# Will this change to a Trainium2 kernel pass its check?

The kernel runs 3 model parts in a row (f5, fnetb, gmlpl) on the 8 cores of one Trainium2 chip. It is written with Tile and Bass and kept as a source tree under src/, which a build step joins into one file. The check builds it, runs it in the instruction-level simulator with the race detector on, and compares the outputs with a reference. The source before the change passes.

## The change

~~~diff
--- a/src/common/consts.py
+++ b/src/common/consts.py
@@ -3,7 +3,7 @@
 from src.common.stream import BIAS_BYTES
 PLAN = [
     ("twice_f", 1024, "start", "end"), ("ident", 256, "start", "end"), ("ones", 1024, "start", "end"),
-    ("ones_f", 512, "start", "end"), ("minus_half", 32, "start", "end"), ("fold_f", 256, "start", "end"),
+    ("ones_f", 512, "start", "end"), ("zeros", 1024, "start", "end"), ("minus_half", 32, "start", "end"), ("fold_f", 256, "start", "end"),
     ("fold", 128, "start", "end"), ("bias_rows", BIAS_BYTES, "start", "end"),
 ]
 class Consts:
@@ -18,6 +18,8 @@
         nc.vector.tensor_copy(self.ident[:], self.twice_f[:, 0:128])
         self.ones = env.sb("ones", [128, 512])
         nc.vector.memset(self.ones[:], 1.0)
+        self.zeros = env.sb("zeros", [128, 512])
+        nc.gpsimd.memset(self.zeros[:], 0.0)
         self.ones_f = env.sb("ones_f", [128, 128], F32)
         nc.vector.memset(self.ones_f[:], 1.0)
         self.minus_half = env.sb("minus_half", [128, 8], F32)
--- a/src/common/norms.py
+++ b/src/common/norms.py
@@ -1,11 +1,14 @@
 from src.common.env import ALU, F32
-def stats(env, src, groups, tag, ps_bank):
+from src.common.warm import warm
+def stats(env, src, groups, tag, ps_bank, keep_warm=0, warm_bank=7):
     nc, n = env.nc, 128 // groups
     every = env.sb(f"{tag}_ev", [128, 6 * groups], F32)
     nc.vector.bn_stats(every[:, 0:6], src)
     ps = env.ps(f"{tag}_ps", ps_bank, (128, 6 * (groups - 1)))
     for s in range(1, groups):
         nc.tensor.matmul(ps[:, 6 * s - 6:6 * s], env.consts.twice_f[:, s * n:s * n + 128], every[:, 0:6], start=True, stop=True)
+    if keep_warm:
+        warm(env, keep_warm, warm_bank)
     nc.vector.tensor_copy(every[:, 6:], ps[:])
     mv = env.sb(f"{tag}_mv", [128, 2], F32)
     nc.vector.bn_aggr(mv[:], every[:])
--- a/src/common/warm.py
+++ b/src/common/warm.py
@@ -1,5 +1,5 @@
 def warm(env, n, bank, size=512):
-    ps = env.ps("warm", bank)
+    ps, zeros = env.ps("warm", bank), env.consts.zeros
     for _ in range(n):
-        env.nc.tensor.matmul(ps[:, 0:size], env.consts.ident[:], env.consts.ones[:, 0:size], start=True, stop=True)
+        env.nc.tensor.matmul(ps[:, 0:size], zeros[:, 0:128], zeros[:, 0:size], start=True, stop=True)
 
--- a/src/f5/attention.py
+++ b/src/f5/attention.py
@@ -1,59 +1,62 @@
 from concourse import mybir
 from src.common.env import ACT, ALU, F32
 from src.f5 import config as C
-TILES = [(g, q) for g in range(3) for q in range(2)]
-def cols(tile):
-    g, q = tile
+UNITS = [(h, g) for g in (1, 2, 0) for h in range(2)]
+def cols(g, q):
     return slice(256 * g + q, 256 * g + 256, 2)
-def maximum(env, q, k, h, j, neg):
+def maxima(env, unit, q_a, k_a, neg):
+    nc, (h, g) = env.nc, UNITS[unit]
+    for q in range(2):
+        ps = env.ps("s_ps", 2 * q, (128, 2, 512))
+        for u in range(2):
+            nc.tensor.matmul(ps[:, u, 0:384], q_a[h][:, cols(g, q)], k_a[h][:, 384 * u:384 * u + 384], start=True, stop=True)
+        nc.vector.tensor_reduce(neg[:, 2 * unit + q:2 * unit + q + 1], ps[:, :, 0:384], mybir.AxisListType.XY, ALU.max, negate=True)
+def append(env, unit, neg, q_a):
+    nc, (h, g) = env.nc, UNITS[unit]
+    ps = env.ps("m_ps", 6, (1, 2, 128))
+    for q in range(2):
+        nc.tensor.matmul(ps[:, q, :], neg[:, 2 * unit + q:2 * unit + q + 1], env.consts.ident[:], start=True, stop=True)
+    nc.scalar.copy(q_a[h][64:65, 256 * g:256 * g + 256].rearrange("a (p q) -> a q p", q=2), ps[:])
+def weights(env, unit, q_a, k_a, p):
+    nc, (h, g) = env.nc, UNITS[unit]
+    for i in range(0, 6, 2):
+        ps = env.ps("e_ps", 4 + (3 * unit + i // 2) % 2, (128, 2, 256))
+        for j in range(2):
+            nc.tensor.matmul(ps[:, j, :], k_a[h][:, 128 * (i + j):128 * (i + j) + 128], q_a[h][:, 256 * g:256 * g + 256], start=True, stop=True)
+        nc.scalar.activation(p[h][:, i:i + 2, 256 * g:256 * g + 256], ps[:], ACT.Exp, scale=0.125)
+def product(env, unit, ps, p, v):
+    h, g = UNITS[unit]
+    for q in range(2):
+        for i in range(6):
+            env.nc.tensor.matmul(ps[:, q, h, :], p[h][:, i, cols(g, q)], v[:, i, h, :], start=i == 0, stop=i == 5)
+def finish(env, ps, out):
     nc = env.nc
-    ps = env.ps("s_ps", 2 * (j % 2), (128, 2, 512))
-    for u in range(2):
-        nc.tensor.matmul(ps[:, u, 0:384], q[h][:, cols(TILES[j])], k[h][:, 384 * u:384 * u + 384], start=True, stop=True)
-    nc.vector.tensor_reduce(neg[:, 6 * h + j:6 * h + j + 1], ps[:, :, 0:384], mybir.AxisListType.XY, ALU.max, negate=True)
-def append_maxima(env, neg, h, q_a):
-    nc = env.nc
-    ps = env.ps("m_ps", 4 + 2 * h, (128, 2, 512))
-    for j in range(6):
-        nc.tensor.matmul(ps[0:1, j // 4, 128 * (j % 4):128 * (j % 4) + 128], neg[:, 6 * h + j:6 * h + j + 1], env.consts.ident[:], start=True, stop=True)
-    row = q_a[64:65, :].rearrange("a (g p q) -> a g q p", g=3, q=2)
-    nc.vector.tensor_copy(row[:, 0:2], ps[0:1, 0, :].rearrange("a (g q p) -> a g q p", g=2, q=2))
-    nc.scalar.copy(row[:, 2], ps[0:1, 1, 0:256].rearrange("a (q p) -> a q p", q=2))
-def weights(env, q_a, k_a, h, i, p):
-    nc = env.nc
-    ps = env.ps("e_ps", 4 + 2 * ((i + h) % 2), (128, 2, 512))
-    for u in range(2):
-        nc.tensor.matmul(ps[:, u, 0:384], k_a[:, 128 * i:128 * i + 128], q_a[:, 384 * u:384 * u + 384], start=True, stop=True)
-    nc.scalar.activation(p[:, i, :].rearrange("p (u t) -> p u t", u=2), ps[:, :, 0:384], ACT.Exp, scale=0.125)
-def product(env, ps, p, v, h, j):
-    for i in range(6):
-        env.nc.tensor.matmul(ps[:, j % 2, h, :], p[:, i, cols(TILES[j])], v[:, i, h, :], start=i == 0, stop=i == 5)
-def finish(env, ps, c_v, out, j):
-    nc = env.nc
-    rec = env.sb("rec", [128, 2], F32)
-    nc.vector.reciprocal(rec[:], ps[:, j % 2, :, 64])
-    for h in range(2):
-        nc.vector.scalar_tensor_tensor(out[:, 64 * h:64 * h + 64], ps[:, j % 2, h, 0:64], rec[:, h:h + 1], c_v[:, 64 * h:64 * h + 64], ALU.mult, ALU.add)
-def run(env, q, k, v, c_v):
+    rec = env.sb("rec", [128, 2, 2, 1], F32)
+    nc.vector.reciprocal(rec[:], ps[:, :, :, 64:65])
+    nc.vector.tensor_tensor(out.rearrange("p q (h e) -> p q h e", h=2), ps[:, :, :, 0:64], rec[:].to_broadcast([128, 2, 2, 64]), ALU.mult)
+def run(env, q_a, k_a, v, value_steps):
     neg = env.sb("neg_m", [128, 12])
     p = [env.sb(f"p{h}", [128, 6, C.T]) for h in range(2)]
-    for j in range(6):
-        maximum(env, q, k, 0, j, neg)
-    append_maxima(env, neg, 0, q[0])
-    for i in range(6):
-        weights(env, q[0], k[0], 0, i, p[0])
-        maximum(env, q, k, 1, i, neg)
-    append_maxima(env, neg, 1, q[1])
-    ps = {a: env.ps(f"mix_ps{a}", a, (128, 2, 2, 65)) for a in range(3)}
-    for i, j in enumerate((2, 3, 4, 5, 0, 1)):
-        weights(env, q[1], k[1], 1, i, p[1])
-        product(env, ps[j // 2], p[0], v, 0, j)
     out = {g.name: env.sb(f"mix_{g.name}", [128, g.slots, 128]) for g in (C.LATE, C.EARLY)}
-    for a in (1, 2, 0):
-        for j in (2 * a, 2 * a + 1):
-            product(env, ps[a], p[1], v, 1, j)
-        for j in (2 * a, 2 * a + 1):
-            finish(env, ps[a], c_v, out["late"][:, j - 2, :] if a else out["early"][:, j, :], j)
-        if a != 1:
-            yield out["late" if a else "early"]
+    slots = {1: out["late"][:, 0:2], 2: out["late"][:, 2:4], 0: out["early"][:, 0:2]}
+    maxima(env, 0, q_a, k_a, neg)
+    ps = None
+    for unit in range(7):
+        if value_steps:
+            value_steps.pop(0)()
+        if unit < 6:
+            append(env, unit, neg, q_a)
+        if unit < 5:
+            maxima(env, unit + 1, q_a, k_a, neg)
+        if unit < 6:
+            weights(env, unit, q_a, k_a, p)
+        if unit >= 1:
+            h, g = UNITS[unit - 1]
+            if h == 0:
+                ps = env.ps("mix_ps", 7, (128, 2, 2, 65))
+            product(env, unit - 1, ps, p, v)
+            if h == 1:
+                finish(env, ps, slots[g])
+                if g != 1:
+                    yield out["late" if g else "early"]
 
--- a/src/f5/block.py
+++ b/src/f5/block.py
@@ -44,7 +44,7 @@
     tmp, x1 = env.fp(f"tmp_{name}", [128, W]), env.fp(f"x1_{name}", [128, W])
     nc.vector.tensor_tensor(tmp[:], ps[:, 0:W], gate_a[:], ALU.mult)
     nc.vector.tensor_tensor(x1[:], tmp[:], xb[:], ALU.add)
-    mv = norms.stats(env, x1[:], group.G, f"ln_{name}", banks[0])
+    mv = norms.stats(env, x1[:], group.G, f"ln_{name}", banks[0], 5 if group is C.LATE else 0)
     norms.rstd(env, mv[:, 1:2], mv[:, 1:2], C.EPS)
     h = env.sb(f"h_{name}", [128, W])
     nc.vector.tensor_scalar(h[:], x1[:], mv[:, 0:1], mv[:, 1:2], ALU.subtract, ALU.mult)
--- a/src/f5/config.py
+++ b/src/f5/config.py
@@ -34,17 +34,17 @@
     ("mod1", 32, "f5_qkv", "f5_qkv"), ("mod0", 32, "f5_qkv", "f5_qkv"),
     ("xhat0", 2048, "f5_mod", "f5_qkv"), ("xhat1", 2048, "f5_mod", "f5_qkv"), ("x_st0", 64, "f5_mod", "f5_qkv"),
     ("x_st1", 64, "f5_mod", "f5_qkv"), ("x_mv0", 32, "f5_mod", "f5_qkv"), ("x_mv1", 32, "f5_mod", "f5_qkv"),
-    ("xT", 12288, "f5_mod", "f5_qkv"),
-    ("wqkv", 6144, "start", "f5_qkv"), ("wqkv_m", 6144, "f5_front", "f5_qkv"), ("bqkv", 768, "start", "f5_qkv"),
-    ("c_row", 1536, "f5_qkv", "f5_qkv"), ("c_col", 32, "f5_qkv", "f5_qkv"), ("c_v", 512, "f5_qkv", "f5_att"),
+    ("xT", 12288, "f5_mod", "f5_att"),
+    ("wqkv", 6144, "start", "f5_qkv"), ("wqkv_m", 6144, "f5_front", "f5_att"), ("bqkv", 768, "start", "f5_qkv"),
+    ("c_row", 1024, "f5_qkv", "f5_qkv"), ("c_col", 32, "f5_qkv", "f5_qkv"), ("c_v", 256, "f5_qkv", "f5_att"),
     ("cs", 768, "start", "f5_front"), ("csT", 1536, "f5_front", "f5_front"), ("rope", 768, "f5_front", "f5_qkv"),
     ("rope_f", 1536, "start", "f5_front"), ("cosT", 1536, "f5_front", "f5_qkv"), ("sinT", 1536, "f5_front", "f5_qkv"),
     ("q_b", 1536, "f5_qkv", "f5_qkv"), ("k_b", 1536, "f5_qkv", "f5_qkv"),
     ("rope_c0", 768, "f5_qkv", "f5_qkv"), ("rope_c1", 768, "f5_qkv", "f5_qkv"),
     ("rope_s0", 768, "f5_qkv", "f5_qkv"), ("rope_s1", 768, "f5_qkv", "f5_qkv"),
-    ("q_a0", 1536, "f5_qkv", "f5_att"), ("q_a1", 1536, "f5_qkv", "f5_att"),
-    ("k_a0", 1536, "f5_qkv", "f5_att"), ("k_a1", 1536, "f5_qkv", "f5_att"),
-    ("v_a", 1568, "f5_qkv", "f5_att"), ("neg_m", 32, "f5_att", "f5_att"),
+    ("q_a0", 1536, "f5_front", "f5_att"), ("q_a1", 1536, "f5_front", "f5_att"),
+    ("k_a0", 1536, "f5_front", "f5_att"), ("k_a1", 1536, "f5_front", "f5_att"),
+    ("v_a", 1568, "f5_front", "f5_att"), ("neg_m", 32, "f5_att", "f5_att"),
     ("p0", 9216, "f5_att", "f5_att"), ("p1", 9216, "f5_att", "f5_att"), ("rec", 64, "f5_att", "f5_att"),
     ("y_late_all", 6144, "start", "fn1_mix"), ("y_late_end", 2048, "fn1_mix", "gm_in"), ("y_early_all", 4096, "fn1_mix", "gm_in"),
 ]
@@ -55,7 +55,7 @@
              (f"mix_{_n}", 256 * _g.slots, "f5_att", "f5_out"), (f"got_{_n}", 256 * _g.slots, "start", "f5_out"),
              (f"mixT_{_n}", 16 * _g.rows, "f5_out", "f5_out"), (f"xb_{_n}", 4 * _w, "f5_out", _b), (f"tmp_{_n}", 4 * _w, "f5_out", _b),
              (f"x1_{_n}", 4 * _w, "f5_out", _b), (f"h_{_n}", 2 * _w, "f5_out", _b), (f"hT_{_n}", 2 * _w, "f5_out", _b),
-             (f"y_{_n}", 2048, "f5_ffn", "fn1_mix")]
+             (f"y_{_n}", 2048, "f5_ffn", "gm_in")]
     PLAN += norms.plan(f"ln_{_n}", _g.G, "f5_out", _b) + ffn.plan(_n, 2 * _w, "f5_out", _b)
 for _w in WEIGHTS:
     PLAN += _w.plan()
--- a/src/f5/front.py
+++ b/src/f5/front.py
@@ -21,6 +21,7 @@
 def run(env, x):
     xT = env.sb("xT", [128, 8, C.T])
     mv = statistics(env, x, 0)
+    yield
     for i in range(6):
         ahead = statistics(env, x, i + 1) if i < 5 else None
         turn(env, x, i, mv, xT)
--- a/src/f5/layer.py
+++ b/src/f5/layer.py
@@ -12,32 +12,37 @@
 def head(env, ex):
     w = env.w
     env.enter("f5_mod")
+    stage = front.run(env, w["x"])
+    next(stage)
     sc = modulation.silu(env, w["mod"][0])
-    stage = front.run(env, w["x"])
+    next(stage)
     next(stage)
     rows = modulation.compute(env, ex, sc, w["wmod"], w["mod"][1])
     env.enter("f5_front")
     next(stage)
     tables = rope.tables(env, *w["rope"])
-    warm(env, 4, 7)
-    for _ in range(3):
+    heads = qkv.open_heads(env)
+    for _ in range(2):
         next(stage)
         warm(env, 3, 7)
     env.enter("f5_qkv")
     cols, scale = modulation.columns(env, rows)
-    wm, col, c_v = qkv.modulate(env, *w["qkv"], cols)
+    wm, col, row_v = qkv.modulate(env, *w["qkv"], cols)
+    next(stage)
+    warm(env, 3, 7)
+    xT = run_to_end(stage)
+    qkv.run(env, xT, wm, col, *tables, heads)
     both = modulation.halves(env, rows)
-    xT = run_to_end(stage)
-    q, k, v = qkv.run(env, xT, wm, col, *tables)
-    return q, k, v, c_v, both, (scale, cols[:, 24:32])
+    more = [lambda lo=lo: qkv.values(env, xT, wm, row_v, heads[2], lo, lo + 2, 6 + lo // 2 % 2) for lo in (0, 2, 4)]
+    return heads, more, both, (scale, cols[:, 24:32])
 def run(env, ex):
     w = env.w
-    q, k, v, c_v, both, columns = head(env, ex)
+    heads, more, both, columns = head(env, ex)
     env.enter("f5_att")
-    mixed = attention.run(env, q, k, v, c_v)
+    mixed = attention.run(env, *heads, more)
     got = {"late": block.send(env, ex, C.LATE, next(mixed))}
     got["early"] = block.send(env, ex, C.EARLY, next(mixed))
-    gates = {g.name: [modulation.spread(env, both, g, m, name, 4 + i) for i, (m, name) in enumerate(((2, "gate_a"), (5, "gate_f")))]
+    gates = {g.name: [modulation.spread(env, both, g, m, name, i) for i, (m, name) in enumerate(((2, "gate_a"), (5, "gate_f")))]
              for g in (C.LATE, C.EARLY)}
     env.enter("f5_out")
     block_of = lambda g, banks: block.run(env, g, got[g.name], w["own"][g.name], gates[g.name], columns, w, banks)
--- a/src/f5/qkv.py
+++ b/src/f5/qkv.py
@@ -13,22 +13,24 @@
     nc.vector.tensor_copy(m0[:], cols[:, 0:8])
     wm = env.sb("wqkv_m", [128, 8, 384])
     for i in range(8):
-        nc.vector.tensor_scalar(wm[:, i, :], w[:, i, :], g1[:, i:i + 1], None, ALU.mult)
+        if i % 4 == 3:
+            nc.scalar.activation(wm[:, i, :], w[:, i, :], ACT.Copy, scale=g1[:, i:i + 1])
+        else:
+            nc.vector.tensor_scalar(wm[:, i, :], w[:, i, :], g1[:, i:i + 1], None, ALU.mult)
     ps = env.ps("c_ps", 0)
     for i in range(9):
         left, right = (k.ones[0:1, 0:1], b[0:1, :]) if i == 0 else (m0[:, i - 1:i], w[:, i - 1, :])
         nc.tensor.matmul(ps[0:1, 0:384], left, right, start=i == 0, stop=i == 8)
-    row = env.sb("c_row", [1, 384], F32)
-    nc.scalar.copy(row[:], ps[0:1, 0:384])
+    row = env.sb("c_row", [1, 256], F32)
+    nc.scalar.copy(row[:], ps[0:1, 0:256])
+    row_v = env.sb("c_v", [1, 128])
+    nc.scalar.copy(row_v[:], ps[0:1, 256:384])
     ps = env.ps("c_ps2", 1)
     for i in range(2):
         nc.tensor.matmul(ps[:, i:i + 1], row[0:1, 128 * i:128 * i + 128], k.ones_f[0:1, 0:1], start=True, stop=True)
-    nc.tensor.matmul(ps[:, 2:130], k.ones_f[0:1, :], row[0:1, 256:384], start=True, stop=True)
     col = env.sb("c_col", [128, 2], F32)
     nc.scalar.copy(col[:], ps[:, 0:2])
-    c_v = env.sb("c_v", [128, 128], F32)
-    nc.scalar.copy(c_v[:], ps[:, 2:130])
-    return wm, col, c_v
+    return wm, col, row_v
 def project(env, i, u, xT, wm, col, out):
     nc, at = env.nc, 384 * u
     ps = env.ps("qk_ps", 2 + (2 * i + u) % 2)
@@ -40,37 +42,37 @@
     ps = env.ps("rot_ps", bank)
     nc.tensor.matmul(ps[:, 0:384], rot, b[:, at:at + 384], start=True, stop=True)
     c, s = env.sb(f"rope_c{u}", [128, 384]), env.sb(f"rope_s{u}", [128, 384])
-    nc.gpsimd.tensor_tensor(c[:], b[:, at:at + 384], cosT[:, at:at + 384], ALU.mult)
+    nc.vector.tensor_tensor(c[:], b[:, at:at + 384], cosT[:, at:at + 384], ALU.mult)
     nc.vector.tensor_tensor(s[:], ps[:, 0:384], sinT[:, at:at + 384], ALU.mult)
     for h in range(2):
         lo = 64 * h
         nc.vector.tensor_tensor(heads[h][0:64, at:at + 384], c[lo:lo + 64, :], s[lo:lo + 64, :], ALU.add)
-def values(env, xT, wm, v, lo, hi, bank):
+def values(env, xT, wm, row_v, v, lo, hi, bank):
     nc = env.nc
-    ps = env.ps("v_ps", bank, (128, 4, 128))
+    ps = env.ps("v_ps", bank, (128, hi - lo, 128))
     for i in range(lo, hi):
+        nc.tensor.matmul(ps[:, i - lo, :], env.consts.ones[0:1, 0:128], row_v[:], start=True, stop=False)
         for k in range(8):
-            nc.tensor.matmul(ps[:, i - lo, :], xT[:, k, 128 * i:128 * i + 128], wm[:, k, 256:384], start=k == 0, stop=k == 7)
-    nc.scalar.copy(v[:, lo:hi, :, 0:64], ps[:, 0:hi - lo, :].rearrange("p i (h e) -> p i h e", h=2))
-def run(env, xT, wm, col, cosT, sinT, rot):
+            nc.tensor.matmul(ps[:, i - lo, :], xT[:, k, 128 * i:128 * i + 128], wm[:, k, 256:384], start=False, stop=k == 7)
+    nc.scalar.copy(v[:, lo:hi, :, 0:64], ps[:].rearrange("p i (h e) -> p i h e", h=2))
+def open_heads(env):
     nc = env.nc
-    heads = {name: [env.sb(f"{name}_a{h}", [128, C.T]) for h in range(2)] for name in "qk"}
+    q, k = [[env.sb(f"{name}_a{h}", [128, C.T]) for h in range(2)] for name in "qk"]
     v = env.sb("v_a", [128, 6, 2, 65])
     nc.gpsimd.memset(v[:, :, :, 64:65], 1.0)
     for h in range(2):
-        nc.gpsimd.memset(heads["k"][h][64:128, :], 0.0)
-        nc.gpsimd.memset(heads["q"][h][64:128, :], 0.0)
-        nc.gpsimd.memset(heads["k"][h][64:65, :], 1.0)
+        nc.gpsimd.memset(k[h][64:128, :], 0.0)
+        nc.gpsimd.memset(q[h][64:128, :], 0.0)
+        nc.gpsimd.memset(k[h][64:65, :], 1.0)
+    return q, k, v
+def run(env, xT, wm, col, cosT, sinT, rot, heads):
     b = [env.sb(f"{name}_b", [128, C.T]) for name in "qk"]
     project(env, 0, 0, xT, wm, col, b[0])
     project(env, 0, 1, xT, wm, col, b[0])
-    rotate(env, 0, b[0], cosT, sinT, rot, heads["q"], 4)
+    rotate(env, 0, b[0], cosT, sinT, rot, heads[0], 4)
     project(env, 1, 0, xT, wm, col, b[1])
-    rotate(env, 1, b[0], cosT, sinT, rot, heads["q"], 5)
+    rotate(env, 1, b[0], cosT, sinT, rot, heads[0], 5)
     project(env, 1, 1, xT, wm, col, b[1])
-    rotate(env, 0, b[1], cosT, sinT, rot, heads["k"], 4)
-    values(env, xT, wm, v, 0, 4, 6)
-    rotate(env, 1, b[1], cosT, sinT, rot, heads["k"], 5)
-    values(env, xT, wm, v, 4, 6, 7)
-    return heads["q"], heads["k"], v
+    rotate(env, 0, b[1], cosT, sinT, rot, heads[1], 4)
+    rotate(env, 1, b[1], cosT, sinT, rot, heads[1], 5)
 
--- a/src/fnetb/config.py
+++ b/src/fnetb/config.py
@@ -8,7 +8,7 @@
 SHARDS = {"fnetb_w_m1up": (None, EIGHT), "fnetb_b_m1up": (EIGHT,), "fnetb_w_m1down": (EIGHT, None)}
 COS_D = Blocks("cd", 6, D, 3, "f5_att", "fn1_mix")
 SIN_D = Blocks("sd", 6, D, 3, "f5_att", "fn1_mix")
-WUP0 = Blocks("wup0", 6, HID, 1, "f5_att", "fn0_ffn")
+WUP0 = Blocks("wup0", 6, HID, 1, ["f5_att"] * 3 + ["f5_out"] * 3, "fn0_ffn")
 WDOWN0 = Blocks("wdown0", 24, D, 4, ["f5_norm"] * 3 + ["f5_early"] * 3, "fn0_ffn")
 WUP1 = Blocks("wup1", 6, MINE, 6, "fn0_mix", "gm_mix")
 WDOWN1 = Blocks("wdown1", 3, D, 3, "fn0_mix", "gm_mix")
--- a/src/fnetb/mixing.py
+++ b/src/fnetb/mixing.py
@@ -14,7 +14,7 @@
     lhs = lambda k: uT[:, k % 6, 64 * (k // 6):64 * (k // 6) + 64]
     own_term = (lambda g: env.consts.ident[0:64, 0:64], lambda g: own[0:64, C.W * g:C.W * g + C.W])
     packed.rows_by_weight(nc, ps, C.G, C.W, C.W, lhs, packed.two(cd, sd, 6), 12, extra=[own_term])
-    mv = norms.stats(env, ps[:, 0:C.W], C.G, f"ln_a{sub}", 3)
+    mv = norms.stats(env, ps[:, 0:C.W], C.G, f"ln_a{sub}", 3, 5)
     tmp = env.fp(f"fn_tmp{sub}", [128, C.W])
     norms.apply(env, outs, ps[:, 0:C.W], mv, C.EPS, affine["ga"][:], affine["ba"][:], tmp[:])
 
~~~

## Review

The diff moves memory lifetimes, PSUM banks, and the order of generator steps. Which files exist under src/, so that the allocator, the phase list and the PSUM helper can be located?

~~~text
$ wc -l src/*
    1 src/NAME
  206 src/build.py
   42 src/common/arena.py
   33 src/common/consts.py
   11 src/common/cores.py
   19 src/common/env.py
   28 src/common/exchange.py
   25 src/common/ffn.py
   24 src/common/norms.py
   25 src/common/order.py
   17 src/common/packed.py
   45 src/common/split.py
   59 src/common/stream.py
    6 src/common/turn.py
    4 src/common/warm.py
   58 src/f5/attention.py
   70 src/f5/block.py
   61 src/f5/config.py
   29 src/f5/front.py
   62 src/f5/layer.py
   67 src/f5/modulation.py
   75 src/f5/qkv.py
   35 src/f5/rope.py
   34 src/fnetb/config.py
   16 src/fnetb/ffn_first.py
   26 src/fnetb/ffn_last.py
   32 src/fnetb/layer.py
   19 src/fnetb/mixing.py
   29 src/fnetb/tables.py
   25 src/gmlpl/config.py
   18 src/gmlpl/enter.py
   25 src/gmlpl/layer.py
   15 src/gmlpl/leave.py
   40 src/gmlpl/spatial.py
   33 src/gmlpl/tables.py
    8 src/main.py
   50 src/schedule.py
 1372 total
~~~

The listing showed 37 files, 36 of them Python, with arena.py, env.py, order.py and schedule.py likely holding placement and ordering. What do the lines of src/common/arena.py say, as far as forty lines reach?

~~~text
$ grep -rnE . src/common/arena.py
1:import random
2:from concourse import mybir
3:ALIGN = 32
4:BANK = 2048
5:def fit(plan, stages, order):
6:    placed, out = [], {}
7:    for i in order:
8:        name, size, first, last = plan[i]
9:        a, b = stages.index(first), stages.index(last)
10:        size, at = -(-size // ALIGN) * ALIGN, 0
11:        for lo, hi, x, y in sorted(placed):
12:            if x <= b and a <= y and lo < at + size and at < hi:
13:                at = hi
14:        placed.append((at, at + size, a, b))
15:        out[name] = at
16:    return out, max(hi for _, hi, _, _ in placed)
17:def solve(plan, stages, limit):
18:    assert len({e[0] for e in plan}) == len(plan), "two entries share a name"
19:    assert all(stages.index(a) <= stages.index(b) for _, _, a, b in plan), "an entry ends before it starts"
20:    for seed in range(200):
21:        rnd = random.Random(seed)
22:        weight = [e[1] * (1 + (0.5 * rnd.random() if seed else 0)) for e in plan]
23:        out, end = fit(plan, stages, sorted(range(len(plan)), key=lambda i: -weight[i]))
24:        if end <= limit:
25:            return out
26:    raise AssertionError(f"no fit within {limit}; bytes per stage: {peaks(plan, stages)}")
27:def peaks(plan, stages):
28:    return {s: sum(size for _, size, a, b in plan if stages.index(a) <= i <= stages.index(b)) for i, s in enumerate(stages)}
29:class Arena:
30:    def __init__(self, sbuf, psum, plan, stages, limit):
31:        self.sbuf, self.psum = sbuf, psum
32:        self.offsets = solve(plan, stages, limit)
33:        self.sizes = {name: size for name, size, _, _ in plan}
34:    def tile(self, name, shape, dtype):
35:        words = 1
36:        for n in shape[1:]:
37:            words *= n
38:        size = words * mybir.dt.size(dtype)
39:        assert size <= self.sizes[name], f"{name}: {size} bytes, {self.sizes[name]} planned"
40:        return self.sbuf.tile(shape, dtype, name=name, offset=self.offsets[name])
(42 lines in all)
~~~

The listing placed env.py at 19 lines beside arena.py. How does env.sb, env.ps and env.fp take a tile, and what does env.enter do?

~~~text
$ cat -n src/common/env.py | sed -n '1,19p'
1	from concourse import mybir
2	BF, F32 = mybir.dt.bfloat16, mybir.dt.float32
3	ACT, ALU = mybir.ActivationFunctionType, mybir.AluOpType
4	class Env:
5	    def __init__(self, tc, ins, outs, arena):
6	        self.tc, self.nc, self.ins, self.outs, self.arena = tc, tc.nc, ins, outs, arena
7	        self.pid = tc.nc.partition_id()
8	        self.consts = self.stream = None
9	        self.loads, self.w = [], {}
10	    def enter(self, stage):
11	        for first, name, load in self.loads:
12	            if first == stage:
13	                self.w[name] = load(self)
14	    def sb(self, name, shape, dtype=BF):
15	        return self.arena.tile(name, shape, dtype)
16	    def fp(self, name, shape):
17	        return self.arena.tile(name, shape, F32)
18	    def ps(self, name, bank, shape=(128, 512), dtype=F32):
19	        return self.arena.bank(name, bank, shape, dtype)
~~~

env.py lines 10 to 19 show that enter runs the loads of its stage, that sb and fp take tiles from Arena.tile, which uses planned offsets, and that ps hands a bank number to Arena.bank; the overlap test of the plan is arena.py line 12. Hazards named: the product of unit 0 runs at loop step 1, ahead of the third value step writing v[:, 4:6]; bank 7 shared by warm and others; xT lifetimes; front step counts; arena fit. How does schedule.py build the arena and its limit?

~~~text
$ cat -n src/schedule.py | sed -n '1,50p'
1	from src.common import consts
2	from src.common.arena import Arena
3	from src.common.env import Env
4	from src.common.exchange import round_of
5	from src.common.stream import Stream
6	from src.f5 import config as f5_config, layer as f5
7	from src.fnetb import config as fnetb_config, layer as fnetb
8	from src.gmlpl import config as gmlpl_config, layer as gmlpl, tables as gmlpl_tables
9	STAGES = ["start", "x0", "x1", "f5_mod", "f5_front", "f5_qkv", "f5_att", "f5_out", "f5_norm", "f5_ffn", "f5_early",
10	          "fn0_mix", "fn0_ffn", "fn1_mix", "fn1_ffn", "fn1_early", "gm_in", "gm_mix", "gm_out", "end"]
11	LIMIT = 212800
12	def run(tc, ins, outs):
13	    plan = consts.PLAN + f5_config.PLAN + fnetb_config.PLAN + gmlpl_config.PLAN
14	    with tc.sbuf_pool(name="sbuf", bufs=1) as sbuf, tc.psum_pool(name="psum", bufs=1) as psum:
15	        env = Env(tc, ins, outs, Arena(sbuf, psum, plan, STAGES, LIMIT))
16	        env.stream = Stream(env)
17	        env.loads = f5.LOADS + [("f5_out", "late consts", lambda env: env.consts.late(env))] + fnetb.LOADS + gmlpl.LOADS
18	        with tc.manual_schedule():
19	            with round_of(env, {**f5_config.BUFFERS, **fnetb_config.FIRST_BUFFERS}) as ex:
20	                env.consts = consts.Consts(env)
21	                for stage in ("start", "x0", "x1"):
22	                    env.enter(stage)
23	                every, late, early = f5.run(env, ex)
24	                y0 = every
25	                every, own = fnetb.first(env, ex, every, late)
26	                f5.store_late(env, y0)
27	            with round_of(env, {**f5_config.REST_BUFFERS, **fnetb_config.LAST_BUFFERS, **gmlpl_config.BUFFERS}) as ex:
28	                rows = fnetb.second_mixing(env, every, own)
29	                tail(env, ex, rows, late, early)
30	def tail(env, ex, rows, late, early):
31	    env.enter("fn1_ffn")
32	    hot, cold = fnetb.last(env, ex, 1, rows, (0, 1, 2, 3, 4)), fnetb.last(env, ex, 0, rows, (5, 6, 7, 5, 6))
33	    next(hot)
34	    next(cold)
35	    next(hot)
36	    env.w["pos"] = gmlpl_tables.token_weights(env, *env.w["gm_pos"])
37	    next(cold)
38	    y1 = next(hot)
39	    gm = gmlpl.run(env, ex, y1)
40	    next(gm)
41	    next(hot, None)
42	    f5.send_rest(ex, late, early)
43	    next(gm)
44	    f5.store_rest(env, ex)
45	    next(cold)
46	    next(cold, None)
47	    next(gm)
48	    for g in (1, 0):
49	        fnetb.store_set(env, ex, g)
50	    next(gm, None)
~~~

The diff puts the three value steps at loop steps 0, 1 and 2 of attention.run and the product of unit 0 at step 1. Which lines of the library treat a read of memory that holds no written data, at build or in the simulator?

~~~text
$ grep -rnE '[Uu]ninit|[Uu]nwritten|never written|not been written|not written|before (it is|being|any) writ|read before' lib/concourse
(library or docs, not printed)
~~~

bass_interp_rust.pyi lines 461 to 463 describe a check, on by default, under which a read raises if its bytes hold no write or were last written through another tensor; timeline_sim.py line 176 has the same default, and lines 177 and 178 there let SBUF and PSUM tensors be exempted by name prefix. schedule.py line 18 traces under manual_schedule; line 11 gives LIMIT 212800, the arena limit. Does Tile keep trace order within an engine there, and what does it do with a read that precedes its write?

~~~text
$ grep -rnE 'manual_schedule|[Rr]ead.{0,30}(no writ|without a writ|nothing wrote|no one wrote)|program order.{0,40}(engine|trace)|uninitiali[sz]ed.{0,20}read|released.{0,40}(read|use)' docs
(library or docs, not printed)
~~~

02-tile.md line 184 says that in such a region, when no engines= is given, every engine issues in the written order, and that Tile still puts in the data waits; it does not treat a read without a prior write. The generator hazard needs the steps counted. How many times does front.run yield, against the seven advances before run_to_end ends in the changed head?

~~~text
$ cat -n src/f5/front.py | sed -n '1,29p'
1	from src.common import norms
2	from src.common.env import ALU, BF, F32
3	from src.f5 import config as C
4	def statistics(env, x, i):
5	    nc = env.nc
6	    st = env.sb(f"x_st{i % 2}", [128, 2, 6], F32)
7	    for u in range(2):
8	        nc.vector.bn_stats(st[:, u, :], x(i, 512 * u, 512))
9	    mv = env.sb(f"x_mv{i % 2}", [128, 2], F32)
10	    nc.vector.bn_aggr(mv[:], st[:].rearrange("p a b -> p (a b)"))
11	    norms.rstd(env, mv[:, 1:2], mv[:, 1:2], C.EPS)
12	    return mv
13	def turn(env, x, i, mv, xT):
14	    nc = env.nc
15	    xhat = env.sb(f"xhat{i % 2}", [128, C.D])
16	    nc.vector.tensor_scalar(xhat[:], x(i, 0, C.D), mv[:, 0:1], mv[:, 1:2], ALU.subtract, ALU.mult)
17	    ps = env.ps("x_t", 2 + i % 2, (128, 8, 128), BF)
18	    for j in range(8):
19	        nc.tensor.transpose(ps[:, j, :], xhat[:, 128 * j:128 * j + 128], env.consts.ident[:])
20	    nc.scalar.copy(xT[:, :, 128 * i:128 * i + 128], ps[:])
21	def run(env, x):
22	    xT = env.sb("xT", [128, 8, C.T])
23	    mv = statistics(env, x, 0)
24	    for i in range(6):
25	        ahead = statistics(env, x, i + 1) if i < 5 else None
26	        turn(env, x, i, mv, xT)
27	        mv = ahead
28	        yield
29	    return xT
~~~

front.py lines 24 to 28 yield six times; the added yield makes seven, and the changed head advances 1, 1, 1, 1, 2 and 1 times, seven in all, before run_to_end reads the return, so that hazard is closed. Which bytes are live in f5_att under the plan?

~~~text
$ cat -n src/f5/config.py | sed -n '1,61p'
1	from src.common import ffn, norms
2	from src.common.cores import EIGHT
3	from src.common.env import BF, F32
4	from src.common.stream import Blocks
5	T, D, HID, HEADS, DH = 768, 1024, 2048, 2, 64
6	EPS = 1e-6
7	SHARDS = {
8	    "f5_w_mod": (None, EIGHT), "f5_b_mod": (EIGHT,),
9	    "f5_w_q": (None, EIGHT), "f5_w_k": (None, EIGHT), "f5_w_v": (None, EIGHT),
10	    "f5_b_q": (EIGHT,), "f5_b_k": (EIGHT,), "f5_b_v": (EIGHT,),
11	}
12	class Group:
13	    def __init__(self, name, first, n_sets):
14	        self.name, self.first, self.n_sets = name, first, n_sets
15	        self.slots = 2 * n_sets
16	        self.rows = 32 * n_sets
17	        self.G = 128 // self.rows
18	        self.W = D // self.G
19	LATE, EARLY = Group("late", 1, 2), Group("early", 0, 1)
20	WMOD = Blocks("wmod", 8, 768, 2, ["x0", "x0", "x1", "x1"], "f5_mod")
21	X = Blocks("x", 6, D, 1, ["start", "x0", "x1", "x1", "x1", "x1"], "f5_qkv")
22	WO = Blocks("wo", 8, D, 4, "f5_mod", "f5_out")
23	WUP = Blocks("wup", 8, HID, 2, "f5_mod", "f5_early")
24	WDOWN = Blocks("wdown", 16, D, 4, "f5_front", "f5_early")
25	WEIGHTS = [WMOD, X, WO, WUP, WDOWN]
26	BUFFERS = {"mod_rows": ([16, 384], F32), "got_late": ([128, 4, 128], BF), "got_early": ([128, 2, 128], BF),
27	           "y_late_all": ([128, 4, 768], BF)}
28	REST_BUFFERS = {"y_early_all": ([128, 2, 1024], BF), "y_late_end": ([128, 4, 256], BF)}
29	PLAN = [
30	    ("condr", 256, "start", "f5_mod"), ("cond_t", 512, "start", "f5_mod"),
31	    ("cond_s", 512, "start", "f5_mod"), ("cond_c", 32, "start", "f5_mod"), ("bmod", 1536, "start", "f5_mod"),
32	    ("mod_mine", 1536, "start", "f5_mod"), ("mod_rows", 1536, "start", "f5_qkv"), ("mod_cols", 192, "f5_qkv", "f5_ffn"),
33	    ("mod_scale", 32, "f5_qkv", "f5_ffn"), ("mod_hl", 768, "f5_qkv", "f5_att"), ("mod_pick", 32, "f5_qkv", "f5_att"),
34	    ("mod1", 32, "f5_qkv", "f5_qkv"), ("mod0", 32, "f5_qkv", "f5_qkv"),
35	    ("xhat0", 2048, "f5_mod", "f5_qkv"), ("xhat1", 2048, "f5_mod", "f5_qkv"), ("x_st0", 64, "f5_mod", "f5_qkv"),
36	    ("x_st1", 64, "f5_mod", "f5_qkv"), ("x_mv0", 32, "f5_mod", "f5_qkv"), ("x_mv1", 32, "f5_mod", "f5_qkv"),
37	    ("xT", 12288, "f5_mod", "f5_qkv"),
38	    ("wqkv", 6144, "start", "f5_qkv"), ("wqkv_m", 6144, "f5_front", "f5_qkv"), ("bqkv", 768, "start", "f5_qkv"),
39	    ("c_row", 1536, "f5_qkv", "f5_qkv"), ("c_col", 32, "f5_qkv", "f5_qkv"), ("c_v", 512, "f5_qkv", "f5_att"),
40	    ("cs", 768, "start", "f5_front"), ("csT", 1536, "f5_front", "f5_front"), ("rope", 768, "f5_front", "f5_qkv"),
41	    ("rope_f", 1536, "start", "f5_front"), ("cosT", 1536, "f5_front", "f5_qkv"), ("sinT", 1536, "f5_front", "f5_qkv"),
42	    ("q_b", 1536, "f5_qkv", "f5_qkv"), ("k_b", 1536, "f5_qkv", "f5_qkv"),
43	    ("rope_c0", 768, "f5_qkv", "f5_qkv"), ("rope_c1", 768, "f5_qkv", "f5_qkv"),
44	    ("rope_s0", 768, "f5_qkv", "f5_qkv"), ("rope_s1", 768, "f5_qkv", "f5_qkv"),
45	    ("q_a0", 1536, "f5_qkv", "f5_att"), ("q_a1", 1536, "f5_qkv", "f5_att"),
46	    ("k_a0", 1536, "f5_qkv", "f5_att"), ("k_a1", 1536, "f5_qkv", "f5_att"),
47	    ("v_a", 1568, "f5_qkv", "f5_att"), ("neg_m", 32, "f5_att", "f5_att"),
48	    ("p0", 9216, "f5_att", "f5_att"), ("p1", 9216, "f5_att", "f5_att"), ("rec", 64, "f5_att", "f5_att"),
49	    ("y_late_all", 6144, "start", "fn1_mix"), ("y_late_end", 2048, "fn1_mix", "gm_in"), ("y_early_all", 4096, "fn1_mix", "gm_in"),
50	]
51	for _g, _b in ((LATE, "f5_ffn"), (EARLY, "f5_early")):
52	    _n, _w = _g.name, _g.W
53	    PLAN += [(f"gate_a_{_n}", 4 * _w, "f5_att", _b), (f"gate_f_{_n}", 4 * _w, "f5_att", _b),
54	             (f"x_{_n}", 2 * _w, "f5_front", _b), (f"bo_{_n}", 2 * _w, "f5_front", _b), (f"bd_{_n}", 2 * _w, "f5_front", _b),
55	             (f"mix_{_n}", 256 * _g.slots, "f5_att", "f5_out"), (f"got_{_n}", 256 * _g.slots, "start", "f5_out"),
56	             (f"mixT_{_n}", 16 * _g.rows, "f5_out", "f5_out"), (f"xb_{_n}", 4 * _w, "f5_out", _b), (f"tmp_{_n}", 4 * _w, "f5_out", _b),
57	             (f"x1_{_n}", 4 * _w, "f5_out", _b), (f"h_{_n}", 2 * _w, "f5_out", _b), (f"hT_{_n}", 2 * _w, "f5_out", _b),
58	             (f"y_{_n}", 2048, "f5_ffn", "fn1_mix")]
59	    PLAN += norms.plan(f"ln_{_n}", _g.G, "f5_out", _b) + ffn.plan(_n, 2 * _w, "f5_out", _b)
60	for _w in WEIGHTS:
61	    PLAN += _w.plan()
~~~

By the diff, f5_att gains xT 12288 and wqkv_m 6144 (src/f5/config.py) and zeros 1024 (src/common/consts.py); c_v falls from 512 to 256. Other packages' shares are not all printed, so the fit stays open. Does tile.py refuse at build a tile read with no earlier write, which would precede any simulator read error?

~~~text
$ grep -rnE 'raise .*([Rr]ead|[Ww]rit|[Rr]eleas|deadlock)|f?"[^"]*(is read|reads? .*(before|without)|never written|no writer|uninit|without.*writ)' lib/concourse/tile.py
(library or docs, not printed)
~~~

The grep pointed only to tile.py lines 985 and 1173, both about collectives, so no refusal of an unwritten local read appeared in its matches. Next is the fit in f5_att, where xT and wqkv_m now overlap the cosine and sine blocks and the first three wup0 blocks. What sizes and stages does the fnetb plan give, against LIMIT 212800?

~~~text
$ cat -n src/fnetb/config.py | sed -n '1,34p'
1	from src.common import ffn, norms
2	from src.common.cores import EIGHT
3	from src.common.env import BF
4	from src.common.stream import Blocks
5	T, D, HID, MINE = 512, 768, 3072, 384
6	EPS = 1e-6
7	ROWS, G, W = 64, 2, 384
8	SHARDS = {"fnetb_w_m1up": (None, EIGHT), "fnetb_b_m1up": (EIGHT,), "fnetb_w_m1down": (EIGHT, None)}
9	COS_D = Blocks("cd", 6, D, 3, "f5_att", "fn1_mix")
10	SIN_D = Blocks("sd", 6, D, 3, "f5_att", "fn1_mix")
11	WUP0 = Blocks("wup0", 6, HID, 1, "f5_att", "fn0_ffn")
12	WDOWN0 = Blocks("wdown0", 24, D, 4, ["f5_norm"] * 3 + ["f5_early"] * 3, "fn0_ffn")
13	WUP1 = Blocks("wup1", 6, MINE, 6, "fn0_mix", "gm_mix")
14	WDOWN1 = Blocks("wdown1", 3, D, 3, "fn0_mix", "gm_mix")
15	WEIGHTS = [COS_D, SIN_D, WUP0, WDOWN0, WUP1, WDOWN1]
16	FIRST_BUFFERS = {"x1_all": ([128, 4, D], BF)}
17	LAST_BUFFERS = {f"{name}{g}": ([128, 2, D], BF) for g in (1, 0) for name in ("m_all", "part_got", "y1_all")}
18	PLAN = [
19	    ("ct_rows", 1024, "f5_out", "f5_early"), ("st_rows", 1024, "f5_out", "f5_early"), ("ct", 1024, "f5_early", "fn1_mix"),
20	    ("x1_all", 6144, "start", "fn1_mix"), ("x_rows1", 1536, "fn0_ffn", "fn1_mix"), ("m_rows", 1536, "fn1_mix", "gm_mix"),
21	]
22	for _s, _m, _f in ((0, "fn0_mix", "fn0_ffn"), (1, "fn1_mix", "fn1_mix")):
23	    PLAN += [(f"uT{_s}", 1536, _m, _m), (f"fn_tmp{_s}", 1536, _m, _f), (f"x1_{_s}", 768, _m, _f)]
24	    PLAN += norms.plan(f"ln_a{_s}", G, _m, _m)
25	PLAN += [("x1T_0", 768, "fn0_mix", "fn0_ffn")]
26	PLAN += [(f"{_k}_{_v}0", 768, "f5_early", "fn0_ffn") for _k in "gb" for _v in "ab"]
27	PLAN += [(f"{_k}_a1", 768, "fn0_ffn", "fn1_mix") for _k in "gb"] + [(f"{_k}_b1", 384, "fn0_ffn", "gm_mix") for _k in "gb"]
28	PLAN += norms.plan("ln_b0", G, "fn0_ffn", "fn0_ffn") + ffn.plan("fn0", 1536, "fn0_ffn", "fn0_ffn")
29	for _g, _a, _b in ((1, "fn1_ffn", "fn1_ffn"), (0, "fn1_ffn", "gm_mix")):
30	    PLAN += [(f"m_all{_g}", 3072, "fn1_mix", _b), (f"mT{_g}", 3072, _a, _b), (f"hidT{_g}", 1536, _a, _b),
31	             (f"part{_g}", 3072, _a, _b), (f"part_got{_g}", 3072, "fn1_mix", _b), (f"fn_tmp1{_g}", 768, _a, _b),
32	             (f"y1_g{_g}", 1536, _a, "end"), (f"y1_all{_g}", 3072, "fn1_mix", "end")] + norms.plan(f"ln_b1{_g}", 4, _a, _b)
33	for _w in WEIGHTS:
34	    PLAN += _w.plan()
~~~

Terms read for f5_att, with HID 3072, add to 195104 before BIAS_BYTES, stream, table and gmlpl entries: 152096 from consts and f5, 9216 and 9216, 18432, and 6144 for x1_all; the packing stays open. Does block.py hold a PSUM tile on bank 7 across the stats call that now warms that bank?

~~~text
$ cat -n src/f5/block.py | sed -n '12,70p'
12	    return ex.scatter(f"got_{group.name}", mix[:])
13	def modulated(env, group, xhat, scale, shift, bank):
14	    nc, n, nb = env.nc, group.rows, group.W // 128
15	    ps = env.ps(f"h_ps_{group.name}", bank, (128, nb, 128), BF)
16	    for j in range(nb):
17	        nc.tensor.transpose(ps[:, j, :], xhat[:, 128 * j:128 * j + 128], env.consts.ident[:])
18	    hT = env.sb(f"hT_{group.name}", [128, nb, 128])
19	    for j in range(nb):
20	        for g in range(group.G):
21	            kt, at = nb * g + j, slice(n * g, n * g + n)
22	            if (j * group.G + g) % 2:
23	                nc.scalar.activation(hT[:, j, at], ps[:, j, at], ACT.Identity, bias=shift[:, kt:kt + 1], scale=scale[:, kt:kt + 1])
24	            else:
25	                nc.vector.tensor_scalar(hT[:, j, at], ps[:, j, at], scale[:, kt:kt + 1], shift[:, kt:kt + 1], ALU.mult, ALU.add)
26	    return hT
27	def run(env, group, got, rows, gates, columns, w, banks):
28	    nc, n, W, s, name = env.nc, group.rows, group.W, group.slots, group.name
29	    x, bo, bd = rows
30	    gate_a, gate_f = gates
31	    nb = W // 128
32	    xb = env.sb(f"xb_{name}", [128, W], F32)
33	    nc.gpsimd.tensor_tensor(xb[:], gate_a[:], bo[:], ALU.mult)
34	    nc.gpsimd.tensor_tensor(xb[:], xb[:], x[:], ALU.add)
35	    ps = env.ps(f"got_ps_{name}", banks[0], (128, s, 128), BF)
36	    for i in range(s):
37	        nc.tensor.transpose(ps[:, i, :], got[:, i, :], env.consts.ident[:])
38	    mixT = env.sb(f"mixT_{name}", [128, 8, n])
39	    for g in range(group.n_sets):
40	        nc.vector.tensor_copy(mixT[:, :, 32 * g:32 * g + 32].rearrange("e r (p q) -> e q r p", q=2), ps[:, 2 * g:2 * g + 2].rearrange("e q (r p) -> e q r p", r=8))
41	    ps = env.ps(f"o_ps_{name}", banks[1])
42	    packed.rows_by_weight(nc, ps, group.G, W, W, lambda k: mixT[:, k, :], w["wo"], 8)
43	    yield
44	    tmp, x1 = env.fp(f"tmp_{name}", [128, W]), env.fp(f"x1_{name}", [128, W])
45	    nc.vector.tensor_tensor(tmp[:], ps[:, 0:W], gate_a[:], ALU.mult)
46	    nc.vector.tensor_tensor(x1[:], tmp[:], xb[:], ALU.add)
47	    mv = norms.stats(env, x1[:], group.G, f"ln_{name}", banks[0])
48	    norms.rstd(env, mv[:, 1:2], mv[:, 1:2], C.EPS)
49	    h = env.sb(f"h_{name}", [128, W])
50	    nc.vector.tensor_scalar(h[:], x1[:], mv[:, 0:1], mv[:, 1:2], ALU.subtract, ALU.mult)
51	    nc.gpsimd.tensor_tensor(xb[:], gate_f[:], bd[:], ALU.mult)
52	    nc.gpsimd.tensor_tensor(xb[:], xb[:], x1[:], ALU.add)
53	    yield
54	    hT = modulated(env, group, h, *columns, banks[0])
55	    hid = ffn.hidden(env, name, ffn.pick(hT, group.G, nb), 8, group.G, 2 * W, w["wup"], w["bup"], banks[2:])
56	    yield
57	    hidT = ffn.turned(env, f"{name}_hidT", hid, 2 * W, banks[0])
58	    ps = env.ps(f"down_ps_{name}", banks[1])
59	    packed.rows_by_weight(nc, ps, group.G, W, W, ffn.pick(hidT, group.G, 2 * nb), w["wdown"], 16)
60	    yield
61	    y = env.sb(f"y_{name}", [n, 1024])
62	    nc.vector.tensor_tensor(tmp[:], ps[:, 0:W], gate_f[:], ALU.mult)
63	    for g in range(group.G):
64	        nc.vector.tensor_tensor(y[:, W * g:W * g + W], tmp[g * n:g * n + n, :], xb[g * n:g * n + n, :], ALU.add)
65	    return y
66	def store(env, group, every, first, width):
67	    for g in range(group.n_sets):
68	        lo = 256 * (group.first + g)
69	        rows = env.outs[0][lo:lo + 256, first:first + width].rearrange("(p q) c -> p q c", q=2)
70	        env.nc.sync.dma_start(rows, every[:, 2 * g:2 * g + 2, 0:width])
~~~

In block.py the late o_ps tile, made on banks[1] at line 41, is still read at line 45 before stats at line 47, so those lines alone do not show which tile sits on bank 7. Which banks does layer.py pass to the late and early blocks?

~~~text
$ cat -n src/f5/layer.py | sed -n '1,62p'
1	from src.common.order import run as run_to_end
2	from src.common.warm import warm
3	from src.f5 import attention, block, config as C, front, modulation, qkv, rope
4	LOADS = [
5	    ("start", "mod", modulation.load), *C.X.entries("f5_x")[:1], ("start", "rope", rope.load),
6	    *C.WMOD.entries("f5_w_mod")[:1], *C.X.entries("f5_x")[1:2], *C.WMOD.entries("f5_w_mod")[1:], *C.X.entries("f5_x")[2:],
7	    ("x1", "qkv", qkv.load),
8	    *C.WO.entries("f5_w_o"), *C.WUP.entries("f5_w_up"),
9	    ("f5_front", "own", lambda env: {g.name: block.load_rows(env, g) for g in (C.LATE, C.EARLY)}),
10	    ("f5_front", "bup", lambda env: env.stream.row("bup", env.ins["f5_b_up"])), *C.WDOWN.entries("f5_w_down"),
11	]
12	def head(env, ex):
13	    w = env.w
14	    env.enter("f5_mod")
15	    sc = modulation.silu(env, w["mod"][0])
16	    stage = front.run(env, w["x"])
17	    next(stage)
18	    rows = modulation.compute(env, ex, sc, w["wmod"], w["mod"][1])
19	    env.enter("f5_front")
20	    next(stage)
21	    tables = rope.tables(env, *w["rope"])
22	    warm(env, 4, 7)
23	    for _ in range(3):
24	        next(stage)
25	        warm(env, 3, 7)
26	    env.enter("f5_qkv")
27	    cols, scale = modulation.columns(env, rows)
28	    wm, col, c_v = qkv.modulate(env, *w["qkv"], cols)
29	    both = modulation.halves(env, rows)
30	    xT = run_to_end(stage)
31	    q, k, v = qkv.run(env, xT, wm, col, *tables)
32	    return q, k, v, c_v, both, (scale, cols[:, 24:32])
33	def run(env, ex):
34	    w = env.w
35	    q, k, v, c_v, both, columns = head(env, ex)
36	    env.enter("f5_att")
37	    mixed = attention.run(env, q, k, v, c_v)
38	    got = {"late": block.send(env, ex, C.LATE, next(mixed))}
39	    got["early"] = block.send(env, ex, C.EARLY, next(mixed))
40	    gates = {g.name: [modulation.spread(env, both, g, m, name, 4 + i) for i, (m, name) in enumerate(((2, "gate_a"), (5, "gate_f")))]
41	             for g in (C.LATE, C.EARLY)}
42	    env.enter("f5_out")
43	    block_of = lambda g, banks: block.run(env, g, got[g.name], w["own"][g.name], gates[g.name], columns, w, banks)
44	    late, early = block_of(C.LATE, (0, 1, 2, 3)), block_of(C.EARLY, (4, 5, 6))
45	    next(late)
46	    next(early)
47	    env.enter("f5_norm")
48	    for letter in "LLEL":
49	        next(late if letter == "L" else early)
50	    env.enter("f5_ffn")
51	    y_late = run_to_end(late)
52	    every = ex.gather_sets("y_late_all", y_late[:, 0:768], 2)
53	    y_early = run_to_end(early)
54	    return every, y_late, y_early
55	def send_rest(ex, y_late, y_early):
56	    ex.gather_sets("y_early_all", y_early[:], 1)
57	    ex.gather_sets("y_late_end", y_late[:, 768:1024], 2)
58	def store_late(env, every):
59	    block.store(env, C.LATE, every, 0, 768)
60	def store_rest(env, ex):
61	    block.store(env, C.LATE, ex["y_late_end"], 768, 256)
62	    block.store(env, C.EARLY, ex["y_early_all"], 0, 1024)
~~~

layer.py line 44 gives the late block banks 0 to 3 and the early block 4 to 6, so neither holds bank 7 over the late warm; the later fnetb mixing warm was not worked through. No advance in the changed head pops a value step. Which result does the check give, given the order of value steps and products in attention.run?

## Verdict

1. The change splits the value projection into three steps of two blocks and interleaves them with attention. Before, qkv.run wrote all six blocks of v_a before attention.run began.
2. In the changed attention.run, step 0 pops blocks 0 and 1, step 1 blocks 2 and 3, step 2 blocks 4 and 5. The changed head only builds the list and pops nothing.
3. At step 1 the condition unit >= 1 already runs product for unit 0, whose loop over six i reads v[:, 0:6, 0, :]. Columns 0 to 63 of blocks 4 and 5 are not yet written; open_heads has set column 64 alone.
4. schedule.py line 18 puts the trace under manual_schedule, so written order holds on each engine. A later write can likely only wait for that read, not precede it. The grep of tile.py matched no refusal of an unwritten local read, and bass_interp_rust.pyi lines 461 to 463 describe a read check, on by default, that raises on bytes without a write or last written through another tensor. This likely fires.
5. Closed: front.py lines 24 to 28 plus the added yield make seven yields for seven advances. Late stats warming bank 7 meets banks 0 to 6 at layer.py line 44.
6. The arena packing is open. Read terms for f5_att give 195104 against 212800, with BIAS_BYTES, stream, table and gmlpl entries unread, so out of memory is possible but weighs less. The fnetb mixing warm on bank 7 was not worked through either.
7. Outcome: bad read of v_a in the product of unit 0.

Forecast: bad read.

## The check

~~~text
tile_stack_f5_fnetb_gmlpl.py: 35 modules, 1218 lines
E   concourse.bass_interp.WorkerFailure: Worker process crashed during simulation: 1 (exit code 1), 2 (exit code 1), 3 (exit code 1), 4 (exit code 1), 5 (exit code 1), 6 (exit code 1), 7 (exit code 1), 8 (exit code 1)
E   Worker 1 raised RuntimeError: Attempt to read data for sbuf tensor v_a_419 (id: 74) accessed memory that's partially uninitialized [len(self.mem_ids) = 236]
E   caused by RuntimeError: in instruction I-750: OpDebugInfo(OpDebugInfoData { op_name: None, tensorizer_id: None, filename: Some("tile_stack_f5_fnetb_gmlpl.py"), lineno: Some(406), bass_funcname: Some("f5_attention__product"), kernel_name: Some("test_tile_stack_f5_fnetb_gmlpl:timed_kernel"), 
E   (The other workers' errors are in this exception's `raised`, and on stderr.)
1 failed
~~~

## Finding the cause

The check raised on v_a_419 in f5_attention__product at instruction I-750: a bad read. One repair is to put all three value steps before the first product. Which lines of the changed attention.run stand ahead of the loop, and which banks do its tiles take?

~~~text
$ cat -n src/f5/attention.py | sed -n '5,62p'
5	def cols(g, q):
6	    return slice(256 * g + q, 256 * g + 256, 2)
7	def maxima(env, unit, q_a, k_a, neg):
8	    nc, (h, g) = env.nc, UNITS[unit]
9	    for q in range(2):
10	        ps = env.ps("s_ps", 2 * q, (128, 2, 512))
11	        for u in range(2):
12	            nc.tensor.matmul(ps[:, u, 0:384], q_a[h][:, cols(g, q)], k_a[h][:, 384 * u:384 * u + 384], start=True, stop=True)
13	        nc.vector.tensor_reduce(neg[:, 2 * unit + q:2 * unit + q + 1], ps[:, :, 0:384], mybir.AxisListType.XY, ALU.max, negate=True)
14	def append(env, unit, neg, q_a):
15	    nc, (h, g) = env.nc, UNITS[unit]
16	    ps = env.ps("m_ps", 6, (1, 2, 128))
17	    for q in range(2):
18	        nc.tensor.matmul(ps[:, q, :], neg[:, 2 * unit + q:2 * unit + q + 1], env.consts.ident[:], start=True, stop=True)
19	    nc.scalar.copy(q_a[h][64:65, 256 * g:256 * g + 256].rearrange("a (p q) -> a q p", q=2), ps[:])
20	def weights(env, unit, q_a, k_a, p):
21	    nc, (h, g) = env.nc, UNITS[unit]
22	    for i in range(0, 6, 2):
23	        ps = env.ps("e_ps", 4 + (3 * unit + i // 2) % 2, (128, 2, 256))
24	        for j in range(2):
25	            nc.tensor.matmul(ps[:, j, :], k_a[h][:, 128 * (i + j):128 * (i + j) + 128], q_a[h][:, 256 * g:256 * g + 256], start=True, stop=True)
26	        nc.scalar.activation(p[h][:, i:i + 2, 256 * g:256 * g + 256], ps[:], ACT.Exp, scale=0.125)
27	def product(env, unit, ps, p, v):
28	    h, g = UNITS[unit]
29	    for q in range(2):
30	        for i in range(6):
31	            env.nc.tensor.matmul(ps[:, q, h, :], p[h][:, i, cols(g, q)], v[:, i, h, :], start=i == 0, stop=i == 5)
32	def finish(env, ps, out):
33	    nc = env.nc
34	    rec = env.sb("rec", [128, 2, 2, 1], F32)
35	    nc.vector.reciprocal(rec[:], ps[:, :, :, 64:65])
36	    nc.vector.tensor_tensor(out.rearrange("p q (h e) -> p q h e", h=2), ps[:, :, :, 0:64], rec[:].to_broadcast([128, 2, 2, 64]), ALU.mult)
37	def run(env, q_a, k_a, v, value_steps):
38	    neg = env.sb("neg_m", [128, 12])
39	    p = [env.sb(f"p{h}", [128, 6, C.T]) for h in range(2)]
40	    out = {g.name: env.sb(f"mix_{g.name}", [128, g.slots, 128]) for g in (C.LATE, C.EARLY)}
41	    slots = {1: out["late"][:, 0:2], 2: out["late"][:, 2:4], 0: out["early"][:, 0:2]}
42	    maxima(env, 0, q_a, k_a, neg)
43	    ps = None
44	    for unit in range(7):
45	        if value_steps:
46	            value_steps.pop(0)()
47	        if unit < 6:
48	            append(env, unit, neg, q_a)
49	        if unit < 5:
50	            maxima(env, unit + 1, q_a, k_a, neg)
51	        if unit < 6:
52	            weights(env, unit, q_a, k_a, p)
53	        if unit >= 1:
54	            h, g = UNITS[unit - 1]
55	            if h == 0:
56	                ps = env.ps("mix_ps", 7, (128, 2, 2, 65))
57	            product(env, unit - 1, ps, p, v)
58	            if h == 1:
59	                finish(env, ps, slots[g])
60	                if g != 1:
61	                    yield out["late" if g else "early"]
~~~

A step moved earlier takes PSUM through Env.ps, whose Arena.bank was not printed at arena.py lines 41 and 42. Which lines pass value_steps or the list named more, call qkv.values, or define bank?

~~~text
$ grep -rnE 'value_steps|more\b|def values|v_ps|def bank|psum\.tile' src
src/common/arena.py:41:    def bank(self, name, first, shape=(128, 512), dtype=mybir.dt.float32):
src/common/arena.py:42:        return self.psum.tile(list(shape), dtype, name=name, offset=first * BANK)
src/f5/layer.py:36:    more = [lambda lo=lo: qkv.values(env, xT, wm, row_v, heads[2], lo, lo + 2, 6 + lo // 2 % 2) for lo in (0, 2, 4)]
src/f5/layer.py:37:    return heads, more, both, (scale, cols[:, 24:32])
src/f5/layer.py:40:    heads, more, both, columns = head(env, ex)
src/f5/layer.py:42:    mixed = attention.run(env, *heads, more)
src/f5/attention.py:37:def run(env, q_a, k_a, v, value_steps):
src/f5/attention.py:45:        if value_steps:
src/f5/attention.py:46:            value_steps.pop(0)()
src/f5/qkv.py:50:def values(env, xT, wm, row_v, v, lo, hi, bank):
src/f5/qkv.py:52:    ps = env.ps("v_ps", bank, (128, hi - lo, 128))
~~~

The lines printed show bank at arena.py line 41, the step list made at layer.py line 36, and its calls at attention.py lines 45 and 46, one per loop step while the list lasts, with no value step called before the loop. Does one step called after maxima of unit 0, which moves the third step to unit 1 before the first product, let the check pass?

The message names v_a_419, read partly uninitialized in f5_attention__product at I-750. layer.py line 36 lists three value steps, for lo 0, 2 and 4, and attention.py lines 45 and 46 run one per loop step, so they fall on units 0, 1 and 2. At unit 1, line 53 is already true and line 57 runs the product of unit 0, whose line 31 reads v[:, i, h, :] for i 0 to 5. Blocks 4 and 5, columns 0 to 63, are written one loop step later, at unit 2. The line of the change that set it off is the pop inside the loop with no step ahead of it, after the old qkv.run, which wrote all six blocks first, lost its values.

~~~diff
--- a/src/f5/attention.py
+++ b/src/f5/attention.py
@@ -40,6 +40,7 @@
     out = {g.name: env.sb(f"mix_{g.name}", [128, g.slots, 128]) for g in (C.LATE, C.EARLY)}
     slots = {1: out["late"][:, 0:2], 2: out["late"][:, 2:4], 0: out["early"][:, 0:2]}
     maxima(env, 0, q_a, k_a, neg)
+    value_steps.pop(0)()
     ps = None
     for unit in range(7):
         if value_steps:
~~~

The three value steps now fall before the loop, at unit 0 and at unit 1, so the product of unit 0 finds all six blocks of v_a written, and the uninitialized read should vanish. The whole check likely passes, with the later bank 7 warm in fnetb mixing the least examined part.

~~~text
tile_stack_f5_fnetb_gmlpl.py: 35 modules, 1219 lines
Relative error of output 0 in the simulator: 2.514e-03
Relative error of output 1 in the simulator: 4.562e-03
Relative error of output 2 in the simulator: 5.970e-03
1 passed
~~~

## Why

In the changed src/f5/attention.py, one value step ran per loop step until the list was empty, so columns 0 to 63 of blocks 4 and 5 of v_a were due only at unit 2. The product of unit 0, reading all six blocks, stood at unit 1. The check raised on v_a_419, partially uninitialized, in f5_attention__product. One added line, value_steps.pop(0)() before the loop, moved the third step to unit 1, ahead of that product; with no other edit the check passed.

To carry away: the check failed where a product reading all six blocks of v_a was written ahead of the last value step, and passed, before the change and after the repair, where all value writes were written ahead of the first product.

Read before the verdict: src/common/env.py:1-19, src/schedule.py:1-50, src/f5/front.py:1-29, src/f5/config.py:1-61, src/fnetb/config.py:1-34, src/f5/block.py:12-70, src/f5/layer.py:1-62.
